# Will this change to a Trainium2 kernel pass its check?

The kernel runs 3 model parts in a row (mamba780, stable3, mt5d) on the 8 cores of one Trainium2 chip. It is written with Tile and Bass and kept as a source tree under src/, which a build step joins into one file. The check builds it, runs it in the instruction-level simulator with the race detector on, and compares the outputs with a reference. The source before the change passes.

## The change

~~~diff
--- /dev/null
+++ b/src/common/clock.py
@@ -0,0 +1,10 @@
+from src.common.arena import BF16
+COLUMNS = 256
+def warm(g, bank, count):
+    k, out = g.consts, g.arena.bank(bank)[:, :COLUMNS]
+    for _ in range(count):
+        g.nc.tensor.matmul(out, k.ident[:], k.ones32[:].bitcast(BF16), start=True, stop=True)
+    if count:
+        g.pe.up(g.nc.tensor.matmul(out, k.ident[:], k.ones32[:].bitcast(BF16), start=True, stop=True))
+        g.finished(k.ident, k.ones32, g.arena.pairs[bank // 2])
+
--- a/src/mamba780/finish.py
+++ b/src/mamba780/finish.py
@@ -2,10 +2,10 @@
 from src.common.arena import F32
 from src.mamba780 import config as c
 Act, Alu, Axis = mybir.ActivationFunctionType, mybir.AluOpType, mybir.AxisListType
-def finish(g, p):
+def finish(g, p, at):
     nc, k, pe, act, dve = g.nc, g.consts, g.pe, g.act, g.dve
     ps = g.arena.bank(0)[:, :c.OUT]
-    sq = dve.up(nc.vector.tensor_reduce(p.sq[:], p.every[:, :, c.OUT:].bitcast(F32).rearrange("p r c -> p (r c)"), Axis.X, Alu.add))
+    sq = at.arrived = dve.up(nc.vector.tensor_reduce(p.sq[:], p.every[:, :, c.OUT:].bitcast(F32).rearrange("p r c -> p (r c)"), Axis.X, Alu.add))
     nc.scalar.wait_ge(dve.sem, sq)
     log = act.up(nc.scalar.activation(p.sq_log[:], p.sq[:], Act.Ln, scale=1.0 / c.INNER, bias=k.eps5[:]))
     nc.scalar.wait_ge(act.sem, log)
--- a/src/mamba780/gate.py
+++ b/src/mamba780/gate.py
@@ -4,7 +4,7 @@
 def gate(g, p, at):
     nc, pe, act, dve = g.nc, g.pe, g.act, g.dve
     shape = [128, c.TILES, 128]
-    ps = g.arena.bank(5)[:, :c.OWN].rearrange("p (m t) -> p m t", m=c.TILES)
+    ps = g.arena.bank(3)[:, :c.OWN].rearrange("p (m t) -> p m t", m=c.TILES)
     nc.tensor.wait_ge(*at.w_z)
     for m in range(c.TILES):
         for kt in range(c.KT):
@@ -18,5 +18,5 @@
     sg = dve.up(nc.vector.scalar_tensor_tensor(p.sg[:], p.gate_tanh[:], 1.0, p.gate[:], Alu.add, Alu.mult))
     nc.vector.wait_ge(dve.sem, max(sg, at.vectors))
     at.sg = dve.up(nc.vector.tensor_tensor(p.sgo[:], p.sg[:], p.g_o.unsqueeze(2).to_broadcast(shape), Alu.mult))
-    g.finished(p.w_z, p.xt, p.gate, p.gate_tanh, p.sg, p.sgo, g.vectors.columns, p.rb, g.arena.pairs[2])
+    g.finished(p.w_z, p.xt, p.gate, p.gate_tanh, p.sg, p.sgo, g.vectors.columns, p.rb, g.arena.pairs[1])
 
--- a/src/mamba780/load.py
+++ b/src/mamba780/load.py
@@ -21,7 +21,7 @@
 def weights(g, p, ins, at, pid):
     u = ins["mamba780_w_u"].rearrange("(p k) c -> p k c", k=c.KT)
     at.w_pair = g.stream.load(p.w_pair, p.w_pair[:], u[:, :, c.INNER:])
+    at.w_z = g.stream.load(p.w_z, p.w_z[:], ins["mamba780_w_z"].rearrange("(p k) c -> p k c", k=c.KT))
     at.w_val = g.stream.load(p.w_val, p.w_val[:], u[:, :, bass.ds(pid * c.OWN, c.OWN)])
-    at.w_z = g.stream.load(p.w_z, p.w_z[:], ins["mamba780_w_z"].rearrange("(p k) c -> p k c", k=c.KT))
     at.w_o = g.stream.load(p.w_o, p.w_o[:], ins["mamba780_w_o"].rearrange("(j p) c -> p j c", p=128))
 
--- a/src/schedule.py
+++ b/src/schedule.py
@@ -2,6 +2,7 @@
 from concourse import mybir
 import concourse.bass as bass
 from src.common import consts
+from src.common.clock import warm
 from src.common.tables import EXP_TANH, LOG_EXP, switch
 from src.mamba780 import conv, decay, finish, gate, links, mix
 from src.mamba780 import load as m_load
@@ -28,48 +29,56 @@
         m_load.weights(g, m, ins, at, at.pid)
         at.rows = g.stream.vectors("rows", nc.sync, g.vectors.loads)
         g.stream.vectors("s_vectors", nc.sync, s_load.vectors(s, ins))
-        s_load.cache(g, s.k, ins["stable3_k_past"])
-        s_load.projections(g, s, ins)
+        s_load.cache(g, s.k[:3], ins["stable3_k_past"])
         switch(g, LOG_EXP)
         at.ready = consts.build(g)
         at.cleared = links.clear(g, m)
         masks.masks(g, s, at)
+        nc.tensor.wait_ge(g.pool.sem, at.ready["ones32"])
+        warm(g, 5, 14)
         conv.diagonals(g, m, at, range(3, 5), at.early, 7)
         m_norm.norm(g, m, at)
         decay.steps(g, m, at)
         switch(g, EXP_TANH)
         conv.diagonals(g, m, at, range(0, 3), at.late, 6)
         at.pair = conv.conv(g, m, at, m.w_pair, at.w_pair, (3, 2), (4, 5))
+        at.vectors = g.vectors.turn(g, at.rows, 7)
+        decay.fade(g, m, at)
+        gate.gate(g, m, at)
+        links.links(g, m, at)
         conv.skips(g, m, at)
-        decay.fade(g, m, at)
-        links.links(g, m, at)
         at.val = conv.conv(g, m, at, m.w_val, at.w_val, (0, 3), (6, 7))
         links.weighted(g, m, at)
-        at.vectors = g.vectors.turn(g, at.rows, 2)
-        gate.gate(g, m, at)
         mix.mix(g, m, at)
         mix.parts(g, m, at)
         switch(g, LOG_EXP)
     x.deal(m.every[:].bitcast(INT32), m.mine[:].bitcast(INT32), "R p S c -> S p R c")
     with g.section("turn a"):
-        turns.turn("ADADADADAD")
+        turns.turn("ADADAD", 0)
     with g.section("mamba out"):
-        finish.finish(g, m)
+        finish.finish(g, m, at)
+        nc.sync.wait_ge(g.dve.sem, at.arrived)
+        s_load.cache(g, s.k[:4], ins["stable3_k_past"], 3)
     x.gather(m.y0[:], m.y[:], "R p c -> S p R c")
     nc.gpsimd.dma_start(out=by_core(outs[0][:, :]), in_=m.y0[:])
     with g.section("turn b"):
-        turns.turn("ADADADADAD")
+        turns.turn("ADADAD", 2)
 def stable(g, m, s, t, at, x, ins, outs, turns):
     nc = g.nc
     with g.section("attention"):
         own = s_load.residual(g, s, m.y0, nc.gpsimd.partition_id())
         s_norm.stats(g, s, at, m.y0)
-        turns.turn("DA")
+        nc.sync.wait_ge(g.dve.sem, at.arrived)
+        s_load.cache(g, s.k, ins["stable3_k_past"], 4)
+        s_load.projections(g, s, ins)
+        turns.turn("DA", 2)
         s_norm.norm(g, s, at, m.y0)
-        turns.turn("ADA")
-        project.project(g, s, at, range(0, 2))
-        turns.turn("DADAD")
-        project.project(g, s, at, range(2, 5))
+        turns.turn("ADADADAD", 2)
+        project.project(g, s, at, range(0, 1))
+        turns.turn("DADA", 0)
+        project.project(g, s, at, range(1, 3))
+        turns.turn("DADA", 0)
+        project.project(g, s, at, range(3, 5))
         v_loads = s_load.cache(g, s.v[:5], ins["stable3_v_past"])
         nc.sync.wait_ge(g.pe.sem, at.h_read)
         s_load.head_weights(g, s, ins, at.pid)
@@ -77,13 +86,25 @@
         nc.sync.wait_ge(g.dve.sem, at.h)
         v_loads += s_load.cache(g, s.v, ins["stable3_v_past"], 5)
         values.clear(g, s, at)
-        project.keep_values(g, s, at)
-        project.turn(g, s, at)
+        project.turn(g, s, at, 0)
         queries.queries(g, s, at)
+        project.turn(g, s, at, 1)
+        project.product(g, s, at)
         softmax.new_scores(g, s, at)
+        scored = []
         for n in range(sc.THIRDS):
+            if n == 2:
+                scores.rows(g, s, at, 0, scored[0])
             scores.scores(g, s, at, turns, n)
-            softmax.softmax(g, s, at, n)
+            scored.append(at.scored)
+        softmax.powers(g, s, at, 0)
+        scores.rows(g, s, at, 1, scored[1])
+        softmax.weights(g, s, at, 0)
+        softmax.powers(g, s, at, 1)
+        scores.rows(g, s, at, 2, scored[2])
+        softmax.weights(g, s, at, 1)
+        softmax.powers(g, s, at, 2)
+        softmax.weights(g, s, at, 2)
         for n in range(sc.THIRDS):
             values.values(g, s, at, v_loads, n)
         values.new_weights(g, s, at)
@@ -117,9 +138,6 @@
         own_attention.scores(g, t, at)
         own_attention.mix(g, t, at)
     x.gather(every1, t.mix[:], "R p t -> S p R t")
-    with g.section("rest out"):
-        out.out(g, s, s.y_rest, s.x_rest, s.wo_rest, 2, sc.REST_OUT)
-    x.gather(t.rests[:], s.y_rest[:], "R p c -> S p R c")
     with g.section("cross attention"):
         halves = add_out.add_out(g, t, at, t.every1, t.wo, t.x, t.x1)
         t_norm.norm(g, t, at, t.x1, 1, halves)
@@ -134,6 +152,9 @@
         cross_attention.softmax(g, t, at)
         cross_attention.mix(g, t, at)
     x.gather(every2, t.cmix[:], "R p t -> S p R t")
+    with g.section("rest out"):
+        out.out(g, s, s.y_rest, s.x_rest, s.wo_rest, 2, sc.REST_OUT)
+    x.gather(t.rests[:], s.y_rest[:], "R p c -> S p R c")
     with g.section("forward"):
         halves = add_out.add_out(g, t, at, t.every2, t.wco, t.x1, t.x2)
         for half in halves:
@@ -154,7 +175,7 @@
     x.gather(t.last[:], t.y[:], "R p c -> S p R c")
     nc.sync.dma_start(out=by_core(outs[2][:, :]), in_=t.last[:])
 def run(g, m, s, t, x, ins, outs):
-    at = SimpleNamespace(pb={}, st={}, diag={})
+    at = SimpleNamespace(pb={}, st={}, diag={}, powers={})
     m.g_o = g.vectors.add(ins["mamba780_g_o"])
     t.gains = [g.vectors.add(ins["mt5d_" + name]) for name in ("g_a", "g_c", "g_m")]
     turns = keys.Keys(g, s)
--- a/src/stable3/keys.py
+++ b/src/stable3/keys.py
@@ -1,9 +1,10 @@
 from src.common.arena import BF16
+from src.common.clock import warm
 from src.stable3 import config as c
 class Keys:
     def __init__(self, g, p):
         self.g, self.p, self.count, self.free, self.turned, self.open = g, p, 0, [None, None], {}, None
-    def turn(self, engines):
+    def turn(self, engines, warm_bank=None):
         g = self.g
         nc, pe, act, dve = g.nc, g.pe, g.act, g.dve
         if self.open is not g.open:
@@ -19,6 +20,8 @@
             for i in range(8):
                 last = nc.tensor.transpose(ps[:, 128 * i:128 * i + 128], flat[:, 128 * i:128 * i + 128], g.consts.ident[:])
             done = pe.up(last)
+            if warm_bank is not None:
+                warm(g, warm_bank, 2)
             count, engine, copy = (act, nc.scalar, nc.scalar.copy) if letter == "A" else (dve, nc.vector, nc.vector.tensor_copy)
             engine.wait_ge(pe.sem, done)
             self.free[side] = self.turned[letter] = count.sem, count.up(copy(flat, ps))
--- a/src/stable3/norm.py
+++ b/src/stable3/norm.py
@@ -7,7 +7,7 @@
     x = y0[:].rearrange("p r c -> p (r c)")
     at.sin = pool.up(nc.gpsimd.tensor_scalar(p.turn[:, 1, :c.ROT], p.turn[:, 1, :c.ROT], -1.0, None, Alu.mult))
     at.gain = pool.up(nc.gpsimd.tensor_copy(p.gain[:], p.gb[:]))
-    sums = dve.up(nc.vector.tensor_reduce(p.sums[:], x.rearrange("p (i c) -> p i c", i=3), Axis.X, Alu.add))
+    sums = at.arrived = dve.up(nc.vector.tensor_reduce(p.sums[:], x.rearrange("p (i c) -> p i c", i=3), Axis.X, Alu.add))
     nc.vector.wait_ge(dve.sem, sums)
     mean = dve.up(nc.vector.scalar_tensor_tensor(p.sums[:], p.sums[:], 1.0, p.weights[:], Alu.mult, Alu.mult, accum_out=p.mean[:]))
     nc.scalar.wait_ge(dve.sem, mean)
@@ -29,7 +29,7 @@
     nc.tensor.wait_ge(dve.sem, at.h)
     nc.vector.wait_ge(pool.sem, at.gain)
     nc.scalar.wait_ge(pool.sem, at.gain)
-    for bank, tiles in ((0, range(0, 7)), (1, range(7, 13)), (5, range(13, c.KT))):
+    for bank, tiles in ((0, range(0, 6)), (1, range(6, 14)), (5, range(14, c.KT))):
         ps = g.arena.bank(bank, BF16)
         for i, kt in enumerate(tiles):
             turned = nc.tensor.transpose(ps[:, 128 * i:128 * i + 128], p.h[:, kt::c.KT], k.ident[:])
--- a/src/stable3/plan.py
+++ b/src/stable3/plan.py
@@ -17,8 +17,8 @@
             ("gb", [128, 2, c.KT], BF16), ("gain", [128, 2, c.KT], F32), ("turn", [c.B, 2, 2 * c.ROT], BF16),
             ("sums", [128, 3], F32), ("weights", [128, 3], F32), ("mean", [128, 1], F32), ("sq", [128, 2], F32), ("var", [128, 1], F32),
             ("log", [128, 1], F32), ("rstd", [128, 1], F32),
-            ("ht", [128, c.KT, c.B], BF16), ("qk", [c.B, 2, c.HEADS, c.HEAD], F32), ("swap", [c.B, 2, c.HEADS, 2, c.ROT], F32),
-            ("q", [c.B, c.OWN], BF16), ("v_new", [c.B, c.OWN], BF16), ("s_new", [c.B, c.HEADS], F32),
+            ("ht", [128, c.KT, c.B], BF16), ("qk", [c.B, 2, c.OWN], BF16), ("straight", [c.B, 2, c.HEADS, 2 * c.ROT], F32), ("swap", [c.B, 2, c.HEADS, 2, c.ROT], F32),
+            ("v_new", [c.B, c.OWN], BF16), ("s_new", [c.B, c.HEADS], F32),
             ("qt", [c.HEAD, c.B, c.HEADS], BF16), ("shift", [c.HEAD, 320], BF16),
             ("new", [128, c.THIRDS], F32), ("top", [128, c.THIRDS], F32), ("shift_by", [128, c.THIRDS], F32), ("total", [128, c.THIRDS], F32),
             ("p_new", [128, c.THIRDS], F32), ("inverse", [128, c.THIRDS], F32),
--- a/src/stable3/project.py
+++ b/src/stable3/project.py
@@ -13,35 +13,33 @@
                                     start=kt == 0, stop=kt == c.KT - 1)
     at.qkv = pe.up(last)
     g.finished(p.ht, *p.w[groups.start:groups.stop], *g.arena.pairs[1:3])
-def keep_values(g, p, at):
-    nc, pe, act = g.nc, g.pe, g.act
+def turn(g, p, at, i):
+    nc, pe, act, dve = g.nc, g.pe, g.act, g.dve
+    ps = g.arena.bank(2 + i)[:c.B, :c.OWN].rearrange("p (h e) -> p h e", h=c.HEADS)
+    out = p.qk[:, i].rearrange("p (h e) -> p h e", h=c.HEADS)
+    nc.vector.wait_ge(pe.sem, at.qkv)
+    nc.vector.wait_ge(g.pool.sem, at.sin)
+    shape = [c.B, c.HEADS, 2 * c.ROT]
+    dve.up(nc.vector.tensor_tensor(p.straight[:, i], ps[:, :, :2 * c.ROT], p.turn[:, 0, :].unsqueeze(1).to_broadcast(shape), Alu.mult))
+    for s in range(2):
+        sin = p.turn[:, 1, c.ROT * s:c.ROT * (s + 1)].unsqueeze(1).to_broadcast([c.B, c.HEADS, c.ROT])
+        crossed = dve.up(nc.vector.tensor_tensor(p.swap[:, i, :, s, :], ps[:, :, c.ROT * (1 - s):c.ROT * (2 - s)], sin, Alu.mult))
+    plain = dve.up(nc.vector.tensor_copy(out[:, :, 2 * c.ROT:], ps[:, :, 2 * c.ROT:]))
+    nc.vector.wait_ge(dve.sem, crossed)
+    at.turned = dve.up(nc.vector.tensor_tensor(out[:, :, :2 * c.ROT], p.straight[:, i], p.swap[:, i].rearrange("p h s r -> p h (s r)"), Alu.add))
+    g.finished(p.qk, p.turn, p.straight, p.swap, g.arena.pairs[1])
+def product(g, p, at):
+    nc, pe, act, dve = g.nc, g.pe, g.act, g.dve
     nc.scalar.wait_ge(pe.sem, at.qkv)
     act.up(nc.scalar.copy(p.v_new[:], g.arena.bank(4)[:c.B, :c.OWN]))
-    g.finished(p.v_new, g.arena.pairs[2])
-def turn(g, p, at):
-    nc, pe, act, dve = g.nc, g.pe, g.act, g.dve
-    both = g.arena.pairs[1][:c.B].rearrange("p (s x) -> p s x", s=2)[:, :, :c.OWN].rearrange("p s (h e) -> p s h e", h=c.HEADS)
-    nc.vector.wait_ge(pe.sem, at.qkv)
-    shape = [c.B, 2, c.HEADS, 2 * c.ROT]
-    straight = dve.up(nc.vector.tensor_tensor(p.qk[:, :, :, :2 * c.ROT], both[:, :, :, :2 * c.ROT], p.turn[:, 0, :].unsqueeze(1).unsqueeze(1).to_broadcast(shape), Alu.mult))
-    nc.vector.wait_ge(g.pool.sem, at.sin)
-    for s in range(2):
-        other = both[:, :, :, c.ROT * (1 - s):c.ROT * (2 - s)]
-        sin = p.turn[:, 1, c.ROT * s:c.ROT * (s + 1)].unsqueeze(1).unsqueeze(1).to_broadcast([c.B, 2, c.HEADS, c.ROT])
-        crossed = dve.up(nc.vector.tensor_tensor(p.swap[:, :, :, s, :], other, sin, Alu.mult))
-    plain = dve.up(nc.vector.tensor_copy(p.qk[:, :, :, 2 * c.ROT:], both[:, :, :, 2 * c.ROT:]))
-    nc.vector.wait_ge(dve.sem, crossed)
-    turned = p.qk[:, :, :, :2 * c.ROT]
-    added = dve.up(nc.vector.tensor_tensor(turned, turned, p.swap[:].rearrange("p i h s r -> p i h (s r)"), Alu.add))
-    nc.vector.wait_ge(dve.sem, added)
-    at.q = dve.up(nc.vector.tensor_copy(p.q[:], p.qk[:, 0].rearrange("p h e -> p (h e)")))
-    product = dve.up(nc.vector.tensor_tensor(p.product[:], p.qk[:, 0], p.qk[:, 1], Alu.mult))
-    nc.vector.wait_ge(dve.sem, product)
+    nc.vector.wait_ge(dve.sem, at.turned)
+    both = dve.up(nc.vector.tensor_tensor(p.product[:].rearrange("p h e -> p (h e)"), p.qk[:, 0], p.qk[:, 1], Alu.mult))
+    nc.vector.wait_ge(dve.sem, both)
     summed = dve.up(nc.vector.tensor_reduce(p.s_new[:], p.product[:], Axis.X, Alu.add))
     nc.vector.wait_ge(dve.sem, summed)
     shape = [c.B, 2, 16, 2]
     new = p.s_new[:].rearrange("p (a l) -> p a l", a=2).unsqueeze(2).to_broadcast(shape)
     for q in range(2):
         at.s_spread = dve.up(nc.vector.tensor_tensor(p.s_spread[:, q], p.by_seq[:, q].unsqueeze(1).unsqueeze(3).to_broadcast(shape), new, Alu.mult))
-    g.finished(p.qk, p.turn, p.swap, p.q, p.product, p.s_new, p.s_spread, p.by_seq, g.arena.pairs[1])
+    g.finished(p.v_new, p.qk, p.product, p.s_new, p.s_spread, p.by_seq, g.arena.pairs[2])
 
--- a/src/stable3/queries.py
+++ b/src/stable3/queries.py
@@ -3,9 +3,9 @@
 def queries(g, p, at):
     nc, k, pe, act, dve = g.nc, g.consts, g.pe, g.act, g.dve
     ps = g.arena.bank(5, BF16)[:c.HEAD, :c.HEADS * c.B]
-    nc.tensor.wait_ge(dve.sem, at.q)
+    nc.tensor.wait_ge(dve.sem, at.turned)
     for h in range(c.HEADS):
-        last = nc.tensor.transpose(ps[:, c.B * h:c.B * h + c.B], p.q[:, c.HEAD * h:c.HEAD * h + c.HEAD], k.ident[:c.B, :c.B])
+        last = nc.tensor.transpose(ps[:, c.B * h:c.B * h + c.B], p.qk[:, 0, c.HEAD * h:c.HEAD * h + c.HEAD], k.ident[:c.B, :c.B])
     done = pe.up(last)
     nc.vector.wait_ge(pe.sem, done)
     qt = dve.up(nc.vector.tensor_copy(p.qt[:], ps.rearrange("p (h b) -> p b h", h=c.HEADS)))
@@ -21,5 +21,5 @@
         engine.wait_ge(pe.sem, done)
         free[side] = count.sem, count.up(copy(p.qb[:, i].rearrange("p m x -> p (m x)"), out))
     at.qb = free
-    g.finished(p.q, p.qt, p.shift, p.qb, k.ident, g.arena.pairs[0], g.arena.pairs[2])
+    g.finished(p.qk, p.qt, p.shift, p.qb, k.ident, g.arena.pairs[0], g.arena.pairs[2])
 
--- a/src/stable3/scores.py
+++ b/src/stable3/scores.py
@@ -17,10 +17,14 @@
                                     start=(i % 8, j) == (0, 0), stop=(i % 8, j) == (7, 4), skip_group_check=True)
             done += count
     at.scored = pe.up(last)
-    nc.vector.wait_ge(pe.sem, at.scored)
+    g.finished(p.qb, *p.k[2 * n:2 * n + 2], banks)
+def rows(g, p, at, n, scored):
+    nc, pe, dve = g.nc, g.pe, g.dve
+    banks = g.arena.pairs[(1, 0, 1)[n]]
+    nc.vector.wait_ge(pe.sem, scored)
     for quarter in range(4):
         quad = slice(32 * quarter, 32 * quarter + 32)
         src = banks[quad, :].rearrange("p (i s x l) -> p x s i l", s=c.LOW, x=4, l=2)[:, quarter]
         at.st[n] = dve.up(nc.vector.transpose(p.st[quad, n, :], src))
-    g.finished(p.qb, p.st, *p.k[2 * n:2 * n + 2], banks)
+    g.finished(p.st, banks)
 
--- a/src/stable3/softmax.py
+++ b/src/stable3/softmax.py
@@ -11,8 +11,8 @@
     nc.scalar.wait_ge(pe.sem, done)
     at.new = act.up(nc.scalar.copy(p.new[:], ps))
     g.finished(p.s_spread, p.third, p.new, p.by_side, p.mask, g.arena.pairs[0])
-def softmax(g, p, at, n):
-    nc, act, dve, pool = g.nc, g.act, g.dve, g.pool
+def powers(g, p, at, n):
+    nc, act, dve = g.nc, g.act, g.dve
     one = slice(n, n + 1)
     nc.vector.wait_ge(dve.sem, max(at.st[n], at.mask))
     nc.vector.wait_ge(act.sem, at.new)
@@ -22,8 +22,12 @@
     shift = dve.up(nc.vector.tensor_scalar(p.shift_by[:, one], p.top[:, one], -c.SCALE, None, Alu.mult))
     nc.scalar.wait_ge(dve.sem, shift)
     act.up(nc.scalar.activation(p.e[:, n, :], p.st[:, n, :], Act.Exp, bias=p.shift_by[:, one], scale=c.SCALE, accum_out=p.total[:, one]))
-    powers = act.up(nc.scalar.activation(p.p_new[:, one], p.new[:, one], Act.Exp, bias=p.shift_by[:, one], scale=c.SCALE))
-    nc.vector.wait_ge(act.sem, powers)
+    at.powers[n] = act.up(nc.scalar.activation(p.p_new[:, one], p.new[:, one], Act.Exp, bias=p.shift_by[:, one], scale=c.SCALE))
+    g.finished(p.top, p.st, p.mask, p.shift_by, p.e, p.total, p.p_new, p.new)
+def weights(g, p, at, n):
+    nc, act, dve, pool = g.nc, g.act, g.dve, g.pool
+    one = slice(n, n + 1)
+    nc.vector.wait_ge(act.sem, at.powers[n])
     total = dve.up(nc.vector.tensor_tensor(p.total[:, one], p.total[:, one], p.p_new[:, one], Alu.add))
     nc.vector.wait_ge(dve.sem, total)
     inverse = dve.up(nc.vector.reciprocal(p.inverse[:, one], p.total[:, one]))
@@ -35,5 +39,5 @@
     for quarter in range(4):
         quad = slice(32 * quarter, 32 * quarter + 32)
         at.pb[n] = dve.up(nc.vector.transpose(p.pb[quad, n, :, :, 2 * quarter:2 * quarter + 2], p.p[quad, n, :].rearrange("p (s x) -> p s x", s=c.LOW)))
-    g.finished(p.top, p.st, p.mask, p.shift_by, p.e, p.total, p.p_new, p.inverse, p.p, p.pb, p.new)
+    g.finished(p.e, p.total, p.p_new, p.inverse, p.p, p.pb)
 
~~~

## Review

The diff splits the one call s_load.cache(g, s.k, ...) into three calls, with [:3], then [:4] from 3, then from 4, and moves s_load.projections behind them. What do cache and projections in src/stable3/load.py do with the slice and the start, and with which waits?

~~~text
$ cat -n src/stable3/load.py | sed -n '1,60p'
1	import concourse.bass as bass
2	from src.stable3 import config as c
3	def vectors(p, ins):
4	    def get(name):
5	        return ins["stable3_" + name]
6	    loads = [(p.gb, p.gb[:, i, :], get(name).rearrange("(p k) -> p k", k=c.KT)) for i, name in enumerate(("g_a", "b_a"))]
7	    for i, name in enumerate(("cos", "sin")):
8	        for s in range(2):
9	            loads.append((p.turn, p.turn[:, i, c.ROT * s:c.ROT * (s + 1)], get(name)[0:1, :].to_broadcast([c.B, c.ROT])))
10	    return loads
11	def projections(g, p, ins):
12	    for i, tile in enumerate(p.w):
13	        for j, name in enumerate(("w_q", "w_k", "w_v")):
14	            rows = ins["stable3_" + name].rearrange("(p k) c -> p k c", k=c.KT)[:, c.GROUP * i:c.GROUP * (i + 1), :]
15	            g.stream.load(tile, tile[:, j], rows)
16	def cache(g, tiles, source, start=0):
17	    tickets = []
18	    for first in range(c.IN_TILE * start, c.IN_TILE * len(tiles), c.IN_LOAD):
19	        tile, at = tiles[first // c.IN_TILE][:].rearrange("p (m x) -> p m x", x=c.ROW), first % c.IN_TILE
20	        rows = source[2 * first:2 * (first + c.IN_LOAD)].rearrange("(m q) h (hi lo) e -> (q h hi) m (lo e)", q=2, lo=c.LOW)
21	        tickets.append(g.stream.load(tiles[first // c.IN_TILE], tile[:, at:at + c.IN_LOAD, :], rows))
22	    return tickets
23	def head_weights(g, p, ins, pid):
24	    rows = ins["stable3_w_o"].rearrange("(k p) c -> p k c", p=c.HEAD)
25	    g.stream.load(p.wo_head, p.wo_head[:], rows[:, :, bass.ds(pid * c.HEAD_OUT, c.HEAD_OUT)])
26	def rest_weights(g, p, ins, pid):
27	    rows = ins["stable3_w_o"].rearrange("(k p) c -> p k c", p=c.HEAD)
28	    g.stream.load(p.wo_rest, p.wo_rest[:, :, :c.MID_OUT], rows[:, :, bass.ds(pid * c.MID_OUT + 768, c.MID_OUT)])
29	    g.stream.load(p.wo_rest, p.wo_rest[:, :, c.MID_OUT:], rows[:, :, bass.ds(pid * c.TAIL_OUT + c.INNER, c.TAIL_OUT)])
30	def residual(g, p, y0, pid):
31	    flat = y0[32:].rearrange("p r c -> p (r c)")
32	    return g.stream.vectors("s_own", g.nc.gpsimd, [
33	        (p.x_head, p.x_head[:], flat[:, bass.ds(pid * c.HEAD_OUT, c.HEAD_OUT)]),
34	        (p.x_rest, p.x_rest[:, :c.MID_OUT], flat[:, bass.ds(pid * c.MID_OUT + 768, c.MID_OUT)]),
35	        (p.x_rest, p.x_rest[:, c.MID_OUT:], flat[:, bass.ds(pid * c.TAIL_OUT, c.TAIL_OUT)]),
36	    ], y0)
~~~

Lines 16-22 show that cache covers IN_TILE*start up to IN_TILE*len(tiles), so 0-3, 3-4 and 4-end meet without gap or overlap, and lines 11-15 load each projection tile through g.stream.load with no wait of their own. Which file defines load and vectors of g.stream, finished and the section class?

~~~text
$ grep -rnE '^class |def (load|vectors|turn|add|finished|section|up|bank|claim|release|build|norm|stats|switch|clear|cache)\b|stream\.(load|vectors)|\.finished\(|Keys\(|turns\.' src/common
src/common/section.py:1:class Count:
src/common/section.py:4:    def up(self, instruction):
src/common/section.py:8:class Program:
src/common/section.py:13:    def section(self, name):
src/common/section.py:15:    def finished(self, *tensors):
src/common/section.py:19:class Section:
src/common/arena.py:5:class Region:
src/common/arena.py:21:class Arena:
src/common/arena.py:29:    def bank(self, i, dtype=F32):
src/common/stream.py:2:class Stream:
src/common/stream.py:9:    def load(self, tensor, out, source):
src/common/stream.py:19:    def vectors(self, name, engine, loads, *sources):
src/common/tables.py:2:def switch(g, name):
src/common/consts.py:4:class Consts:
src/common/consts.py:17:def build(program):
src/common/consts.py:28:    program.finished(*k.tensors)
src/common/vectors.py:3:class Vectors:
src/common/vectors.py:8:    def add(self, source):
src/common/vectors.py:14:    def turn(self, g, ticket, bank):
src/common/vectors.py:21:        g.finished(self.rows, self.columns, g.consts.ident, g.arena.pairs[bank // 2])
src/common/exchange.py:2:class Exchange:
~~~

The grep placed load and vectors at src/common/stream.py:9 and 19, finished and Section at src/common/section.py:15 and 19. The load order of w_z and w_val, of cache and of projections now differs. In src/common/stream.py, which queue takes a load, how many semaphores do loads rotate over, and what does the engine wait for before it reuses one?

~~~text
$ cat -n src/common/stream.py | sed -n '1,40p'
1	DEPTH = 8
2	class Stream:
3	    def __init__(self, tc):
4	        self.tc, self.nc = tc, tc.nc
5	        self.ring = [tc.alloc_semaphore(f"load{i}") for i in range(DEPTH)]
6	        self.counts, self.issued, self.done = [0] * DEPTH, 0, None
7	    def enter(self, done):
8	        self.counts, self.done = [0] * DEPTH, done
9	    def load(self, tensor, out, source):
10	        slot = self.issued % DEPTH
11	        sem = self.ring[slot]
12	        if self.counts[slot]:
13	            self.nc.sync.wait_ge(sem, self.counts[slot])
14	        self.nc.sync.dma_start(out=out, in_=source).then_inc(sem, 16)
15	        self.issued += 1
16	        self.counts[slot] += 16
17	        self.done[(sem, self.counts[slot])] = [tensor[:]]
18	        return sem, self.counts[slot]
19	    def vectors(self, name, engine, loads, *sources):
20	        sem, count = self.tc.alloc_semaphore(name), 16 * len(loads)
21	        for _, out, source in loads:
22	            engine.dma_start(out=out, in_=source).then_inc(sem, 16)
23	        self.done[(sem, count)] = [t[:] for t in {id(t): t for t in [*sources, *(t for t, _, _ in loads)]}.values()]
24	        return sem, count
~~~

Lines 1-18 show that every load is issued on nc.sync, that 8 semaphores rotate, that a reuse waits for the slot's earlier count, and that enter sets the counts to zero. What do Section and finished in src/common/section.py do with the done table and the tiles named in finished?

~~~text
$ cat -n src/common/section.py | sed -n '1,60p'
1	class Count:
2	    def __init__(self, tc, name):
3	        self.sem, self.n = tc.alloc_semaphore(name), 0
4	    def up(self, instruction):
5	        instruction.then_inc(self.sem, 1)
6	        self.n += 1
7	        return self.n
8	class Program:
9	    def __init__(self, tc, arena, consts, vectors, stream):
10	        self.tc, self.nc, self.arena, self.consts, self.vectors, self.stream = tc, tc.nc, arena, consts, vectors, stream
11	        self.pe, self.act, self.dve, self.pool = (Count(tc, n) for n in ("pe", "act", "dve", "pool"))
12	        self.open = None
13	    def section(self, name):
14	        return Section(self, name)
15	    def finished(self, *tensors):
16	        for count in (self.pe, self.act, self.dve, self.pool):
17	            if count.n:
18	                self.open.done.setdefault((count.sem, count.n), []).extend(t[:] for t in tensors)
19	class Section:
20	    def __init__(self, program, name):
21	        self.program, self.done = program, {}
22	        self.guard = program.tc.tile_critical(name=name, done=self.done)
23	    def __enter__(self):
24	        p = self.program
25	        for count in (p.pe, p.act, p.dve, p.pool):
26	            count.n = 0
27	        p.open = self
28	        p.stream.enter(self.done)
29	        self.guard.__enter__()
30	        return self
31	    def __exit__(self, *error):
32	        self.program.open = None
33	        return self.guard.__exit__(*error)
~~~

Lines 15-33 show that finished files its tiles in done under the current counts and that each section resets the four counters; what tile_critical makes of done was not shown. Hazard one: the diff now issues k loads inside the attention section itself, where their tickets are dropped. In src/stable3/keys.py, which k tile does each turn touch, and which wait, if any, orders it behind the load?

~~~text
$ cat -n src/stable3/keys.py | sed -n '1,45p'
1	from src.common.arena import BF16
2	from src.stable3 import config as c
3	class Keys:
4	    def __init__(self, g, p):
5	        self.g, self.p, self.count, self.free, self.turned, self.open = g, p, 0, [None, None], {}, None
6	    def turn(self, engines):
7	        g = self.g
8	        nc, pe, act, dve = g.nc, g.pe, g.act, g.dve
9	        if self.open is not g.open:
10	            self.open, self.free, self.turned = g.open, [None, None], {}
11	        start = self.count // c.TURNS
12	        for letter in engines:
13	            tile, at = self.p.k[self.count // c.TURNS], self.count % c.TURNS
14	            flat = tile[:, 1024 * at:1024 * at + 1024]
15	            side = self.count % 2
16	            ps = g.arena.bank(6 + side, BF16)
17	            if self.free[side]:
18	                nc.tensor.wait_ge(*self.free[side])
19	            for i in range(8):
20	                last = nc.tensor.transpose(ps[:, 128 * i:128 * i + 128], flat[:, 128 * i:128 * i + 128], g.consts.ident[:])
21	            done = pe.up(last)
22	            count, engine, copy = (act, nc.scalar, nc.scalar.copy) if letter == "A" else (dve, nc.vector, nc.vector.tensor_copy)
23	            engine.wait_ge(pe.sem, done)
24	            self.free[side] = self.turned[letter] = count.sem, count.up(copy(flat, ps))
25	            self.count += 1
26	        g.finished(g.consts.ident, g.arena.pairs[3], *self.p.k[start:-(-self.count // c.TURNS)])
~~~

Lines 12-26 show that turn number count reads and rewrites p.k[count // c.TURNS], and its waits are free[side] and pe alone, not a load ticket. Whether a turn in the attention section reaches k[4] depends on TURNS and on turns elsewhere. What are TURNS, IN_TILE and IN_LOAD, and which lines under src/stable3 call turn?

~~~text
$ grep -rnE '\b(TURNS|IN_TILE|IN_LOAD|THIRDS|GROUP|KT|OWN|HEAD|HEADS|B|ROW|LOW|ROT) *=|c\.TURNS|IN_TILE|turns\.turn\(|THIRDS\)|"k|"w\b|p\.w\b|\.k\b|s\.w\b|p\.k =|p\.w =' src/stable3
src/stable3/config.py:1:B = 96
src/stable3/config.py:5:KT = D // 128
src/stable3/config.py:6:GROUP = 4
src/stable3/config.py:7:HEADS = 4
src/stable3/config.py:8:HEAD = 80
src/stable3/config.py:9:ROT = 10
src/stable3/config.py:10:LOW = 8
src/stable3/config.py:11:ROW = HEAD * LOW
src/stable3/config.py:12:OWN = HEADS * HEAD
src/stable3/config.py:20:IN_TILE = 8
src/stable3/config.py:21:IN_LOAD = 4
src/stable3/config.py:22:TURNS = IN_TILE * ROW // 1024
src/stable3/values.py:29:        if pair % c.IN_LOAD == 0:
src/stable3/values.py:31:        tile = p.v[pair // c.IN_TILE]
src/stable3/values.py:33:            first, edge = c.ROW * (pair % c.IN_TILE) + c.HEAD * s, (pair % c.IN_LOAD, s) == (c.IN_LOAD - 1, c.LOW - 1)
src/stable3/project.py:10:        tile = p.w[kt // c.GROUP]
src/stable3/project.py:15:    g.finished(p.ht, *p.w[groups.start:groups.stop], *g.arena.pairs[1:3])
src/stable3/plan.py:9:        self.k = [keys.take(f"s_k{i}", [128, c.IN_TILE * c.ROW], BF16) for i in range(c.PAIRS // c.IN_TILE)]
src/stable3/plan.py:10:        self.v = [values.take(f"s_v{i}", [128, c.IN_TILE * c.ROW], BF16) for i in range(c.PAIRS // c.IN_TILE)]
src/stable3/scores.py:13:        tile, done = p.k[pair // c.IN_TILE], 0
src/stable3/scores.py:15:            count, chunk, col = len(shifts), 128 * (5 * (pair % c.IN_TILE) + j), 64 * i + 8 * first
src/stable3/scores.py:25:    g.finished(p.qb, p.st, *p.k[2 * n:2 * n + 2], banks)
src/stable3/load.py:12:    for i, tile in enumerate(p.w):
src/stable3/load.py:18:    for first in range(c.IN_TILE * start, c.IN_TILE * len(tiles), c.IN_LOAD):
src/stable3/load.py:19:        tile, at = tiles[first // c.IN_TILE][:].rearrange("p (m x) -> p m x", x=c.ROW), first % c.IN_TILE
src/stable3/load.py:21:        tickets.append(g.stream.load(tiles[first // c.IN_TILE], tile[:, at:at + c.IN_LOAD, :], rows))
src/stable3/keys.py:11:        start = self.count // c.TURNS
src/stable3/keys.py:13:            tile, at = self.p.k[self.count // c.TURNS], self.count % c.TURNS
src/stable3/keys.py:26:        g.finished(g.consts.ident, g.arena.pairs[3], *self.p.k[start:-(-self.count // c.TURNS)])
~~~

TURNS is 8*640/1024 = 5, and no turn call lies under src/stable3. The diff's turns before "ADADADAD", 6 + 6 + 2 = 14, plus 8 reach number 21, while 20 and 21 divided by 5 give k[4], loaded in the section of that call. Does tile_critical in lib/concourse order accesses inside a section, or only at its edges?

~~~text
$ grep -rnE 'tile_critical|class .*Critical|critical.*done|done.*critical' lib/concourse
(library or docs, not printed)
~~~

The grep pointed to lib/concourse/tile_rust.pyi at 297 to 302, 673 and, for the definition, 849. The k[4] hazard and the same one for the w tiles turn on the rules there. What does the stub say about ordering within the body and the meaning of done?

~~~text
$ cat -n lib/concourse/tile_rust.pyi | sed -n '845,922p'
(library or docs, not printed)
~~~

The stub shows done as a table from a semaphore and a count to access patterns, and does not state the ordering inside a body. What do the pages in docs/ say of tile_critical: who orders accesses within it, and what done grants to the sections after it?

~~~text
$ grep -rnE 'tile_critical|done=' docs
(library or docs, not printed)
~~~

The grep pointed to docs/trainium-docs/programming-models/02-tile.md lines 118 to 160, where line 118 says that Tile places no waits from one instruction of a section body to another, even on one engine. Line 149 says that with done the ordering is shared. Does that sharing cover a load and a reader in the same body, and what starts a section's access to a tile?

~~~text
$ cat -n docs/trainium-docs/programming-models/02-tile.md | sed -n '116,166p'
(library or docs, not printed)
~~~

Lines 118 and 153 show that, with done=, Tile holds an instruction of a body until prior work on its tensors is over, and makes code after the section wait for a listed tile's value where that code depends on what the body did with the tile; the order of a load and its reader in one body is left to the kernel. So k[4] under turns 20 and 21, and the w tiles under project, are the kernel's to order in the attention section. Which waits does the tensor engine have in src/, and is any of them on a load ticket of k or w?

~~~text
$ grep -rnE 'tensor\.wait_ge|barrier|\.ring\b|drain|engine\.wait_ge\(\*|at\.w_|at\.k_|wait_critical' src
src/stable3/norm.py:29:    nc.tensor.wait_ge(dve.sem, at.h)
src/stable3/queries.py:6:    nc.tensor.wait_ge(dve.sem, at.q)
src/stable3/queries.py:12:    nc.tensor.wait_ge(dve.sem, qt)
src/stable3/queries.py:18:            nc.tensor.wait_ge(*free[side])
src/stable3/values.py:16:    nc.tensor.wait_ge(dve.sem, spread)
src/stable3/values.py:26:    nc.tensor.wait_ge(dve.sem, at.pb[n])
src/stable3/values.py:30:            nc.tensor.wait_ge(*tickets[pair // c.IN_LOAD])
src/stable3/values.py:42:    nc.tensor.wait_ge(dve.sem, at.new_diag)
src/stable3/project.py:7:        nc.tensor.wait_ge(dve.sem, at.ht_dve)
src/stable3/project.py:8:        nc.tensor.wait_ge(act.sem, at.ht_act)
src/stable3/scores.py:6:        nc.tensor.wait_ge(*ready)
src/stable3/scores.py:8:        nc.tensor.wait_ge(g.act.sem, at.new)
src/stable3/scores.py:10:        nc.tensor.wait_ge(dve.sem, at.st[0])
src/stable3/softmax.py:8:    nc.tensor.wait_ge(dve.sem, at.s_spread)
src/stable3/softmax.py:9:    nc.tensor.wait_ge(*at.qb[0])
src/stable3/keys.py:18:                nc.tensor.wait_ge(*self.free[side])
src/mamba780/mix.py:8:    nc.tensor.wait_ge(dve.sem, at.skip)
src/mamba780/mix.py:9:    nc.tensor.wait_ge(dve.sem, at.vd)
src/mamba780/mix.py:24:    nc.tensor.wait_ge(*at.w_o)
src/mamba780/mix.py:25:    nc.tensor.wait_ge(dve.sem, at.mg)
src/mamba780/mix.py:35:    nc.tensor.wait_ge(act.sem, at.m2)
src/mamba780/norm.py:7:    nc.tensor.wait_ge(pool.sem, at.ready["ident"])
src/mamba780/norm.py:8:    nc.tensor.wait_ge(*at.x)
src/mamba780/norm.py:29:    nc.tensor.wait_ge(dve.sem, diag)
src/mamba780/decay.py:7:    nc.tensor.wait_ge(dve.sem, at.xt)
src/mamba780/decay.py:30:    nc.tensor.wait_ge(dve.sem, at.adt_up)
src/mamba780/links.py:14:    nc.tensor.wait_ge(dve.sem, at.pair)
src/mamba780/links.py:25:    nc.tensor.wait_ge(dve.sem, at.val)
src/mamba780/gate.py:8:    nc.tensor.wait_ge(*at.w_z)
src/mamba780/conv.py:8:    nc.tensor.wait_ge(g.pool.sem, at.ready["ident"])
src/mamba780/conv.py:9:    nc.tensor.wait_ge(*ticket)
src/mamba780/conv.py:37:    nc.tensor.wait_ge(*ready)
src/mamba780/conv.py:45:    nc.tensor.wait_ge(dve.sem, wide)
src/mamba780/conv.py:46:    nc.tensor.wait_ge(*at.diag[first + n - 1])
src/mamba780/conv.py:47:    nc.tensor.wait_ge(g.pool.sem, at.cleared)
src/mamba780/load.py:23:    at.w_pair = g.stream.load(p.w_pair, p.w_pair[:], u[:, :, c.INNER:])
src/mamba780/load.py:24:    at.w_val = g.stream.load(p.w_val, p.w_val[:], u[:, :, bass.ds(pid * c.OWN, c.OWN)])
src/mamba780/load.py:25:    at.w_z = g.stream.load(p.w_z, p.w_z[:], ins["mamba780_w_z"].rearrange("(p k) c -> p k c", k=c.KT))
src/mamba780/load.py:26:    at.w_o = g.stream.load(p.w_o, p.w_o[:], ins["mamba780_w_o"].rearrange("(j p) c -> p j c", p=128))
src/schedule.py:42:        at.pair = conv.conv(g, m, at, m.w_pair, at.w_pair, (3, 2), (4, 5))
(59 lines in all)
~~~

The 40 of 59 printed lines show every match under src/stable3: project.py:7-8, norm.py:29 and keys.py:18 wait on dve, act or free, and none on a k or w load. The cut hides later lines of schedule.py and files after it. Does the simulator report such a read through the race detector, or as an unwritten read first?

~~~text
$ grep -rnE '[Rr]ace detect|detect_race|[Uu]ninitiali[sz]ed|unwritten|never written|before it is written' docs
(library or docs, not printed)
~~~

Whether an unwritten read would be reported first stays open. The weight lies on k[4] and the w tiles, whose loads now share one section body with their readers and have no printed wait on the tensor engine. PSUM banks were not opened and stay open. What does the check report for the changed kernel?

## Verdict

1. The change moves the load of k[3] to "mamba out", and those of k[4], k[5] and all w tiles into "attention"; cache's ranges (load.py:18) meet without gap or overlap.
2. Before, these loads lay in an earlier section. With done= (section.py:22), Tile holds an instruction of a body until prior work on its tensors is over (02-tile.md:153), and places no waits from one instruction of the body to another (line 118).
3. k[3] stays ordered: loaded in "mamba out", and read from turn 15 on, in "attention". TURNS is 8*640/1024 = 5.
4. k[4] fires: 6 + 6 + 2 turns precede "ADADADAD", which covers numbers 14 to 21. Turns 20 and 21 give k[4] (keys.py:13), loaded earlier in the same body. The tickets are dropped; keys.py:18 and 23 wait on free and pe, and norm.py:29 waits on dve. Turns 22 to 29 touch k[4] and k[5] likewise.
5. w fires likewise: load.py:15 drops its tickets, and project.py:7-8 wait for ht alone. Ring waits (stream.py:13) hold nc.sync, not the tensor engine.
6. Semaphores: at.arrived is set and awaited inside one section each time, so the reset at section.py:25-26 does no harm.
7. Open: the new banks of gate, warm and vectors.turn, and whether an unwritten read is reported before the race. The greatest risk is step 4, DMA write against transpose read with nothing between them: likely a data race.

Forecast: data race.

## The check

~~~text
tile_stack_mamba780_stable3_mt5d.py: 43 modules, 1515 lines
E   concourse.bass_interp.WorkerRaceCondition: Worker process crashed during simulation: 1 (exit code 1), 2 (exit code 1), 3 (exit code 1), 4 (exit code 1), 5 (exit code 1), 6 (exit code 1), 7 (exit code 1), 8 (exit code 1)
E   Worker 1 raised bass_rust.RaceCondition: Single-core race (core 0)
E   READ(timed_kernel/s_k4_159) without proper synchronization with prior op WRITE(timed_kernel/s_k4_159) that updates load4 to 32, but this READ only waited on load4 >= 16. The prior op is SDMA packets on HWDGE queue of SP (qSPDynamicHW) engines 0,1,2,3,4,5,6,7,8,9,10,11,12,13,14,15 (#25 on engine 0).
E   Prior Instruction I-986 :  SP DMACopy wait:S[load4]>=16 out=[dt.bfloat16@timed_kernel/s_k4_159_set:[[5120, 128], [640, 4], [1, 640]]] in=[dt.bfloat16@stable3_k_past_set+2621440:[[640, 128], [81920, 4], [1, 640]]] queue=qSPDynamicHW mode=Copy oob_is_err=True cce_op=AluOpType.bypass single_packet=False ant_dge_precooked=True  update:S[load4]+=16 layer=timed_kernel
E   Current Instruction I-1176 :  PE Matmult wait:S[act]>=51 out=[dt.bfloat16@pair3_set:[[2048, 128], [1, 128]]] in=[dt.bfloat16@timed_kernel/ident_94_set:[[128, 128], [1, 128]], dt.bfloat16@timed_kernel/s_k4_159_set:[[5120, 128], [1, 128]]] start_tensor_calc=True stop_tensor_calc=True is_transpose=True tile_size=(128, 128) tile_position=(0, 0)  layer=timed_kernel
E   Prior WRITE AP: PhysicalAccessPattern(ap=[[5120, 128], [640, 4], [1, 640]], offset=0, dtype=dt.bfloat16, dynamic_ap_info=None, memref='timed_kernel/s_k4_159', memsetref='timed_kernel/s_k4_159_set', shape_register=None, bass_ap=None)
E   Current READ AP: PhysicalAccessPattern(ap=[[5120, 128], [1, 128]], offset=0, dtype=dt.bfloat16, dynamic_ap_info=None, memref='timed_kernel/s_k4_159', memsetref='timed_kernel/s_k4_159_set', shape_register=None, bass_ap=None)
E   Shadow view of prior WRITE:623
E   Shadow view of current READ:807
E   Prior Instruction Traceback:
E     File "test_sim_stack_mamba780_stable3_mt5d.py", line 1161, in test_tile_stack_mamba780_stable3_mt5d
E       _rtest()
E     File "test_sim_stack_mamba780_stable3_mt5d.py", line 867, in test_tile_stack_mamba780_stable3_mt5d
E       _ret = tile_stack_mamba780_stable3_mt5d_kernel(tc, ins, outs)
E     File "src/main.py:33, in tile_stack_mamba780_stable3_mt5d_kernel
E       schedule__run(g, m, s, t, common_exchange__Exchange(cc), ins, outs)
E     File "src/schedule.py:183, in schedule__run
E       schedule__stable(g, m, s, t, at, x, ins, outs, turns)
E     File "src/schedule.py:72, in schedule__stable
E       stable3_load__cache(g, s.k, ins["stable3_k_past"], 4)
E     File "src/stable3/load.py:21, in stable3_load__cache
E       tickets.append(g.stream.load(tiles[first // stable3_config__IN_TILE], tile[:, at:at + stable3_config__IN_LOAD, :], rows))
E     File "src/common/stream.py:14, in load
E       self.nc.sync.dma_start(out=out, in_=source).then_inc(sem, 16)
E   Current Instruction Traceback:
E     File "test_sim_stack_mamba780_stable3_mt5d.py", line 1161, in test_tile_stack_mamba780_stable3_mt5d
E       _rtest()
E     File "test_sim_stack_mamba780_stable3_mt5d.py", line 867, in test_tile_stack_mamba780_stable3_mt5d
E       _ret = tile_stack_mamba780_stable3_mt5d_kernel(tc, ins, outs)
E     File "src/main.py:33, in tile_stack_mamba780_stable3_mt5d_kernel
E       schedule__run(g, m, s, t, common_exchange__Exchange(cc), ins, outs)
E     File "src/schedule.py:183, in schedule__run
E       schedule__stable(g, m, s, t, at, x, ins, outs, turns)
E     File "src/schedule.py:76, in schedule__stable
E       turns.turn("ADADADAD", 2)
E     File "src/stable3/keys.py:21, in turn
E       last = nc.tensor.transpose(ps[:, 128 * i:128 * i + 128], flat[:, 128 * i:128 * i + 128], g.consts.ident[:])
E   caused by RuntimeError: in instruction I-1176: OpDebugInfo(OpDebugInfoData { op_name: None, tensorizer_id: None, filename: Some("tile_stack_mamba780_stable3_mt5d.py"), lineno: Some(936), bass_funcname: Some("stable3_keys__Keys.turn"), kernel_name: Some("test_tile_stack_mamba780_stable3_mt5d:timed_kernel"), 
E   (The other workers' errors are in this exception's `raised`, and on stderr.)
1 failed
~~~

## Finding the cause

The output answers: a RaceCondition on s_k4, written by the load of schedule.py:72, read by the turn of schedule.py:76, with load4 needing 32 while 16 had been awaited. The w tiles were not named by it. In src/stable3/project.py, where in the loop over groups is each w tile first read, and what waits stand before it?

~~~text
$ cat -n src/stable3/project.py | sed -n '1,46p'
1	from concourse import mybir
2	from src.stable3 import config as c
3	Act, Alu, Axis = mybir.ActivationFunctionType, mybir.AluOpType, mybir.AxisListType
4	def project(g, p, at, groups):
5	    nc, pe, act, dve = g.nc, g.pe, g.act, g.dve
6	    if 0 in groups:
7	        nc.tensor.wait_ge(dve.sem, at.ht_dve)
8	        nc.tensor.wait_ge(act.sem, at.ht_act)
9	    for kt in range(c.GROUP * groups.start, c.GROUP * groups.stop):
10	        tile = p.w[kt // c.GROUP]
11	        for i in range(3):
12	            last = nc.tensor.matmul(g.arena.bank(2 + i)[:c.B, :c.OWN], p.ht[:, kt, :], tile[:, i, kt % c.GROUP, :],
13	                                    start=kt == 0, stop=kt == c.KT - 1)
14	    at.qkv = pe.up(last)
15	    g.finished(p.ht, *p.w[groups.start:groups.stop], *g.arena.pairs[1:3])
16	def turn(g, p, at, i):
17	    nc, pe, act, dve = g.nc, g.pe, g.act, g.dve
18	    ps = g.arena.bank(2 + i)[:c.B, :c.OWN].rearrange("p (h e) -> p h e", h=c.HEADS)
19	    out = p.qk[:, i].rearrange("p (h e) -> p h e", h=c.HEADS)
20	    nc.vector.wait_ge(pe.sem, at.qkv)
21	    nc.vector.wait_ge(g.pool.sem, at.sin)
22	    shape = [c.B, c.HEADS, 2 * c.ROT]
23	    dve.up(nc.vector.tensor_tensor(p.straight[:, i], ps[:, :, :2 * c.ROT], p.turn[:, 0, :].unsqueeze(1).to_broadcast(shape), Alu.mult))
24	    for s in range(2):
25	        sin = p.turn[:, 1, c.ROT * s:c.ROT * (s + 1)].unsqueeze(1).to_broadcast([c.B, c.HEADS, c.ROT])
26	        crossed = dve.up(nc.vector.tensor_tensor(p.swap[:, i, :, s, :], ps[:, :, c.ROT * (1 - s):c.ROT * (2 - s)], sin, Alu.mult))
27	    plain = dve.up(nc.vector.tensor_copy(out[:, :, 2 * c.ROT:], ps[:, :, 2 * c.ROT:]))
28	    nc.vector.wait_ge(dve.sem, crossed)
29	    at.turned = dve.up(nc.vector.tensor_tensor(out[:, :, :2 * c.ROT], p.straight[:, i], p.swap[:, i].rearrange("p h s r -> p h (s r)"), Alu.add))
30	    g.finished(p.qk, p.turn, p.straight, p.swap, g.arena.pairs[1])
31	def product(g, p, at):
32	    nc, pe, act, dve = g.nc, g.pe, g.act, g.dve
33	    nc.scalar.wait_ge(pe.sem, at.qkv)
34	    act.up(nc.scalar.copy(p.v_new[:], g.arena.bank(4)[:c.B, :c.OWN]))
35	    nc.vector.wait_ge(dve.sem, at.turned)
36	    both = dve.up(nc.vector.tensor_tensor(p.product[:].rearrange("p h e -> p (h e)"), p.qk[:, 0], p.qk[:, 1], Alu.mult))
37	    nc.vector.wait_ge(dve.sem, both)
38	    summed = dve.up(nc.vector.tensor_reduce(p.s_new[:], p.product[:], Axis.X, Alu.add))
39	    nc.vector.wait_ge(dve.sem, summed)
40	    shape = [c.B, 2, 16, 2]
41	    new = p.s_new[:].rearrange("p (a l) -> p a l", a=2).unsqueeze(2).to_broadcast(shape)
42	    for q in range(2):
43	        at.s_spread = dve.up(nc.vector.tensor_tensor(p.s_spread[:, q], p.by_seq[:, q].unsqueeze(1).unsqueeze(3).to_broadcast(shape), new, Alu.mult))
44	    g.finished(p.v_new, p.qk, p.product, p.s_new, p.s_spread, p.by_seq, g.arena.pairs[2])
~~~

The traceback of the failed check placed the load at schedule.py:72 and the reader at schedule.py:76, in one section. A ticket counts from the entry of its own section. Which lines of src/schedule.py run between those two?

~~~text
$ cat -n src/schedule.py | sed -n '22,100p'
22	def mamba(g, m, s, at, x, ins, outs, turns):
23	    nc = g.nc
24	    with g.section("mamba in"):
25	        at.x = g.stream.vectors("m_x", nc.scalar, [(m.x, m.x[:], ins["mamba780_x"][:, :])])
26	        at.early = g.stream.vectors("m_early", nc.scalar, m_load.early(m, ins))
27	        at.pid = nc.sync.partition_id()
28	        at.late = g.stream.vectors("m_late", nc.sync, m_load.late(m, ins, at.pid))
29	        m_load.weights(g, m, ins, at, at.pid)
30	        at.rows = g.stream.vectors("rows", nc.sync, g.vectors.loads)
31	        g.stream.vectors("s_vectors", nc.sync, s_load.vectors(s, ins))
32	        s_load.cache(g, s.k[:3], ins["stable3_k_past"])
33	        switch(g, LOG_EXP)
34	        at.ready = consts.build(g)
35	        at.cleared = links.clear(g, m)
36	        masks.masks(g, s, at)
37	        nc.tensor.wait_ge(g.pool.sem, at.ready["ones32"])
38	        warm(g, 5, 14)
39	        conv.diagonals(g, m, at, range(3, 5), at.early, 7)
40	        m_norm.norm(g, m, at)
41	        decay.steps(g, m, at)
42	        switch(g, EXP_TANH)
43	        conv.diagonals(g, m, at, range(0, 3), at.late, 6)
44	        at.pair = conv.conv(g, m, at, m.w_pair, at.w_pair, (3, 2), (4, 5))
45	        at.vectors = g.vectors.turn(g, at.rows, 7)
46	        decay.fade(g, m, at)
47	        gate.gate(g, m, at)
48	        links.links(g, m, at)
49	        conv.skips(g, m, at)
50	        at.val = conv.conv(g, m, at, m.w_val, at.w_val, (0, 3), (6, 7))
51	        links.weighted(g, m, at)
52	        mix.mix(g, m, at)
53	        mix.parts(g, m, at)
54	        switch(g, LOG_EXP)
55	    x.deal(m.every[:].bitcast(INT32), m.mine[:].bitcast(INT32), "R p S c -> S p R c")
56	    with g.section("turn a"):
57	        turns.turn("ADADAD", 0)
58	    with g.section("mamba out"):
59	        finish.finish(g, m, at)
60	        nc.sync.wait_ge(g.dve.sem, at.arrived)
61	        s_load.cache(g, s.k[:4], ins["stable3_k_past"], 3)
62	    x.gather(m.y0[:], m.y[:], "R p c -> S p R c")
63	    nc.gpsimd.dma_start(out=by_core(outs[0][:, :]), in_=m.y0[:])
64	    with g.section("turn b"):
65	        turns.turn("ADADAD", 2)
66	def stable(g, m, s, t, at, x, ins, outs, turns):
67	    nc = g.nc
68	    with g.section("attention"):
69	        own = s_load.residual(g, s, m.y0, nc.gpsimd.partition_id())
70	        s_norm.stats(g, s, at, m.y0)
71	        nc.sync.wait_ge(g.dve.sem, at.arrived)
72	        s_load.cache(g, s.k, ins["stable3_k_past"], 4)
73	        s_load.projections(g, s, ins)
74	        turns.turn("DA", 2)
75	        s_norm.norm(g, s, at, m.y0)
76	        turns.turn("ADADADAD", 2)
77	        project.project(g, s, at, range(0, 1))
78	        turns.turn("DADA", 0)
79	        project.project(g, s, at, range(1, 3))
80	        turns.turn("DADA", 0)
81	        project.project(g, s, at, range(3, 5))
82	        v_loads = s_load.cache(g, s.v[:5], ins["stable3_v_past"])
83	        nc.sync.wait_ge(g.pe.sem, at.h_read)
84	        s_load.head_weights(g, s, ins, at.pid)
85	        nc.sync.wait_ge(*own)
86	        nc.sync.wait_ge(g.dve.sem, at.h)
87	        v_loads += s_load.cache(g, s.v, ins["stable3_v_past"], 5)
88	        values.clear(g, s, at)
89	        project.turn(g, s, at, 0)
90	        queries.queries(g, s, at)
91	        project.turn(g, s, at, 1)
92	        project.product(g, s, at)
93	        softmax.new_scores(g, s, at)
94	        scored = []
95	        for n in range(sc.THIRDS):
96	            if n == 2:
97	                scores.rows(g, s, at, 0, scored[0])
98	            scores.scores(g, s, at, turns, n)
99	            scored.append(at.scored)
100	        softmax.powers(g, s, at, 0)
~~~

Lines 71 to 81 show both loads, the turns and the project calls in one section with no tensor-engine wait on a load between; project.py:10-13 reads p.w[kt // GROUP] first at the head of each group. Deferred rows are the next risk. Which banks and waits does src/stable3/scores.py use now?

~~~text
$ cat -n src/stable3/scores.py | sed -n '1,40p'
1	from src.stable3 import config as c
2	def scores(g, p, at, keys, n):
3	    nc, pe, dve = g.nc, g.pe, g.dve
4	    banks = g.arena.pairs[(1, 0, 1)[n]]
5	    for ready in [*at.qb, *keys.turned.values()]:
6	        nc.tensor.wait_ge(*ready)
7	    if n == 1:
8	        nc.tensor.wait_ge(g.act.sem, at.new)
9	    elif n == 2:
10	        nc.tensor.wait_ge(dve.sem, at.st[0])
11	    for i in range(c.IN_THIRD):
12	        pair = c.IN_THIRD * n + i
13	        tile, done = p.k[pair // c.IN_TILE], 0
14	        for j, (first, shifts) in enumerate(c.CUTS):
15	            count, chunk, col = len(shifts), 128 * (5 * (pair % c.IN_TILE) + j), 64 * i + 8 * first
16	            last = nc.tensor.matmul(banks[:, col:col + 8 * count], tile[:, chunk:chunk + 128], p.qb[:, done:done + count, pair, :],
17	                                    start=(i % 8, j) == (0, 0), stop=(i % 8, j) == (7, 4), skip_group_check=True)
18	            done += count
19	    at.scored = pe.up(last)
20	    g.finished(p.qb, *p.k[2 * n:2 * n + 2], banks)
21	def rows(g, p, at, n, scored):
22	    nc, pe, dve = g.nc, g.pe, g.dve
23	    banks = g.arena.pairs[(1, 0, 1)[n]]
24	    nc.vector.wait_ge(pe.sem, scored)
25	    for quarter in range(4):
26	        quad = slice(32 * quarter, 32 * quarter + 32)
27	        src = banks[quad, :].rearrange("p (i s x l) -> p x s i l", s=c.LOW, x=4, l=2)[:, quarter]
28	        at.st[n] = dve.up(nc.vector.transpose(p.st[quad, n, :], src))
29	    g.finished(p.st, banks)
~~~

A ticket holds the semaphore and the count of its load (stream.py:18); values.py:30 already waits on tickets of a cache call. How does src/stable3/values.py index its tickets per load, and which PSUM banks does values write while rows 2 may still read pair 1?

~~~text
$ cat -n src/stable3/values.py | sed -n '1,60p'
1	from concourse import mybir
2	from src.stable3 import config as c
3	Alu = mybir.AluOpType
4	def clear(g, p, at):
5	    nc, pe, pool = g.nc, g.pe, g.pool
6	    nc.gpsimd.wait_ge(pe.sem, at.qkv)
7	    at.pb_zero = pool.up(nc.gpsimd.memset(p.pb[:], 0.0))
8	    pool.up(nc.gpsimd.memset(p.every[:, 32 * c.B:], 0.0))
9	    g.finished(p.pb, p.every)
10	def new_weights(g, p, at):
11	    nc, k, pe, dve = g.nc, g.consts, g.pe, g.dve
12	    shape = [128, c.THIRDS, 32]
13	    nc.vector.wait_ge(dve.sem, at.p_new)
14	    pairs = p.by_pair[:].rearrange("p i q -> p (i q)").unsqueeze(1).to_broadcast(shape)
15	    spread = dve.up(nc.vector.tensor_tensor(p.p_spread[:], pairs, p.p_new[:].unsqueeze(2).to_broadcast(shape), Alu.mult))
16	    nc.tensor.wait_ge(dve.sem, spread)
17	    ps = g.arena.bank(1)[:c.B, :c.HEADS]
18	    done = pe.up(nc.tensor.matmul(ps, p.p_spread[:].rearrange("p n i -> p (n i)"), p.by_head[:].rearrange("p a l -> p (a l)"), start=True, stop=True))
19	    nc.vector.wait_ge(pe.sem, done)
20	    shape = [c.B, c.HEADS, c.B]
21	    at.new_diag = dve.up(nc.vector.tensor_tensor(p.new_diag[:], k.ident32[:c.B, :c.B].unsqueeze(1).to_broadcast(shape), ps.unsqueeze(2).to_broadcast(shape), Alu.mult))
22	    g.finished(p.p_spread, p.by_pair, p.p_new, p.by_head, p.new_diag, k.ident32, g.arena.pairs[0])
23	def values(g, p, at, tickets, n):
24	    nc, pe, dve = g.nc, g.pe, g.dve
25	    mix = g.arena.bank(5)[:, :c.HEADS * c.B].rearrange("p (h b) -> p b h", h=c.HEADS)
26	    nc.tensor.wait_ge(dve.sem, at.pb[n])
27	    for i in range(c.IN_THIRD):
28	        pair = c.IN_THIRD * n + i
29	        if pair % c.IN_LOAD == 0:
30	            nc.tensor.wait_ge(*tickets[pair // c.IN_LOAD])
31	        tile = p.v[pair // c.IN_TILE]
32	        for s in range(c.LOW):
33	            first, edge = c.ROW * (pair % c.IN_TILE) + c.HEAD * s, (pair % c.IN_LOAD, s) == (c.IN_LOAD - 1, c.LOW - 1)
34	            cols = c.HEAD if edge else 128
35	            last = nc.tensor.matmul(mix[:cols, 2 * pair:2 * pair + 2, :], tile[:, first:first + cols], p.pb[:, n, s, i, :],
36	                                    start=(pair, s) == (0, 0), stop=False, skip_group_check=True)
37	    pe.up(last)
38	    g.finished(p.pb, *p.v[2 * n:2 * n + 2], g.arena.pairs[2])
39	def finish(g, p, at):
40	    nc, pe, act, dve = g.nc, g.pe, g.act, g.dve
41	    mix = g.arena.bank(5)[:c.HEAD, :c.HEADS * c.B].rearrange("p (h b) -> p h b", h=c.HEADS)
42	    nc.tensor.wait_ge(dve.sem, at.new_diag)
43	    for h in range(c.HEADS):
44	        last = nc.tensor.matmul(mix[:, h, :], p.v_new[:, c.HEAD * h:c.HEAD * h + c.HEAD], p.new_diag[:, h, :], start=False, stop=h == 3, skip_group_check=True)
45	    done = pe.up(last)
46	    nc.vector.wait_ge(pe.sem, done)
47	    dve.up(nc.vector.tensor_copy(p.mix[:], mix))
48	    g.finished(p.v_new, p.new_diag, p.mix, g.arena.pairs[2])
~~~

scores.py and values.py answer: tickets go by pair // IN_LOAD, values writes bank 5, and new_weights writes bank 1 after at.p_new, so neither touches pair 1. In "attention", the turns with warm bank 0 follow norm's transposes into bank 0. In src/stable3/norm.py, which engines copy the banks out, and do at.ht_dve and at.ht_act cover them?

~~~text
$ cat -n src/stable3/norm.py | sed -n '1,50p'
1	from concourse import mybir
2	from src.common.arena import BF16
3	from src.stable3 import config as c
4	Act, Alu, Axis = mybir.ActivationFunctionType, mybir.AluOpType, mybir.AxisListType
5	def stats(g, p, at, y0):
6	    nc, k, act, dve, pool = g.nc, g.consts, g.act, g.dve, g.pool
7	    x = y0[:].rearrange("p r c -> p (r c)")
8	    at.sin = pool.up(nc.gpsimd.tensor_scalar(p.turn[:, 1, :c.ROT], p.turn[:, 1, :c.ROT], -1.0, None, Alu.mult))
9	    at.gain = pool.up(nc.gpsimd.tensor_copy(p.gain[:], p.gb[:]))
10	    sums = at.arrived = dve.up(nc.vector.tensor_reduce(p.sums[:], x.rearrange("p (i c) -> p i c", i=3), Axis.X, Alu.add))
11	    nc.vector.wait_ge(dve.sem, sums)
12	    mean = dve.up(nc.vector.scalar_tensor_tensor(p.sums[:], p.sums[:], 1.0, p.weights[:], Alu.mult, Alu.mult, accum_out=p.mean[:]))
13	    nc.scalar.wait_ge(dve.sem, mean)
14	    for i, span in enumerate((slice(0, c.REPEAT), slice(c.REPEAT, c.INNER))):
15	        squares = act.up(nc.scalar.activation(p.h[:, span], x[:, span], Act.Square, bias=p.mean[:], accum_out=p.sq[:, i:i + 1]))
16	    nc.vector.wait_ge(act.sem, squares)
17	    var = dve.up(nc.vector.scalar_tensor_tensor(p.var[:], p.sq[:, 0:1], 2.0, p.sq[:, 1:2], Alu.mult, Alu.add))
18	    nc.scalar.wait_ge(dve.sem, var)
19	    log = act.up(nc.scalar.activation(p.log[:], p.var[:], Act.Ln, scale=1.0 / c.D, bias=k.eps6[:]))
20	    nc.scalar.wait_ge(act.sem, log)
21	    at.rstd = act.up(nc.scalar.activation(p.rstd[:], p.log[:], Act.Exp, scale=-0.5))
22	    g.finished(y0, p.sums, p.weights, p.mean, p.h, p.sq, p.var, p.log, p.rstd, p.turn, p.gain, p.gb, k.eps6)
23	def norm(g, p, at, y0):
24	    nc, k, pe, act, dve, pool = g.nc, g.consts, g.pe, g.act, g.dve, g.pool
25	    x = y0[:].rearrange("p r c -> p (r c)")
26	    nc.vector.wait_ge(act.sem, at.rstd)
27	    for out, cols in ((slice(0, c.INNER), slice(0, c.INNER)), (slice(c.INNER, c.D), slice(0, c.REPEAT))):
28	        at.h = dve.up(nc.vector.tensor_scalar(p.h[:, out], x[:, cols], p.mean[:], p.rstd[:], Alu.add, Alu.mult))
29	    nc.tensor.wait_ge(dve.sem, at.h)
30	    nc.vector.wait_ge(pool.sem, at.gain)
31	    nc.scalar.wait_ge(pool.sem, at.gain)
32	    for bank, tiles in ((0, range(0, 6)), (1, range(6, 14)), (5, range(14, c.KT))):
33	        ps = g.arena.bank(bank, BF16)
34	        for i, kt in enumerate(tiles):
35	            turned = nc.tensor.transpose(ps[:, 128 * i:128 * i + 128], p.h[:, kt::c.KT], k.ident[:])
36	        at.h_read = pe.up(turned)
37	        (nc.scalar if bank == 1 else nc.vector).wait_ge(pe.sem, at.h_read)
38	        for i, kt in enumerate(tiles):
39	            src, gain, bias = ps[:, 128 * i + 32:128 * i + 128], p.gain[:, 0, kt:kt + 1], p.gain[:, 1, kt:kt + 1]
40	            if bank == 1:
41	                at.ht_act = act.up(nc.scalar.activation(p.ht[:, kt, :], src, Act.Identity, scale=gain, bias=bias))
42	            else:
43	                at.ht_dve = dve.up(nc.vector.tensor_scalar(p.ht[:, kt, :], src, gain, bias, Alu.mult, Alu.add))
44	    g.finished(y0, p.mean, p.h, p.rstd, p.gain, p.ht, k.ident, g.arena.pairs[0], g.arena.pairs[2])
~~~

A new field can hand the tickets from the loads to the turns and to project. Which lines of src/ already use the names at.w, at.keys, loads, Keys or h_read, so that no name is taken twice, and where is projections called?

~~~text
$ grep -rnE 'at\.(w|keys|k_loads|w_loads)\b|Keys\(|\.loads\b|h_read|projections\(|\.tickets|SimpleNamespace\(' src
src/stable3/norm.py:36:        at.h_read = pe.up(turned)
src/stable3/norm.py:37:        (nc.scalar if bank == 1 else nc.vector).wait_ge(pe.sem, at.h_read)
src/stable3/load.py:11:def projections(g, p, ins):
src/schedule.py:30:        at.rows = g.stream.vectors("rows", nc.sync, g.vectors.loads)
src/schedule.py:73:        s_load.projections(g, s, ins)
src/schedule.py:83:        nc.sync.wait_ge(g.pe.sem, at.h_read)
src/schedule.py:137:        own_attention.projections(g, t, at)
src/schedule.py:178:    at = SimpleNamespace(pb={}, st={}, diag={}, powers={})
src/schedule.py:181:    turns = keys.Keys(g, s)
src/common/vectors.py:7:        self.used, self.loads = 0, []
src/common/vectors.py:12:        self.loads.append((self.rows, self.rows[first:first + n, :], source.rearrange("(k p) -> k p", p=128)))
src/mt5d/own_attention.py:6:def projections(g, p, at):
~~~

norm.py:37-43 answers: vector copies banks 0 and 5, scalar bank 1, and project.py:7-8 waits for the last count of each before warm on bank 0. The attribute names .tickets and at.w_loads are free, and schedule.py:73 is the call of the stable3 projections. Does a wait on the load tickets before the turns and before each w group let the kernel pass?

The message names WRITE s_k4, the load of schedule.py:72 that takes load4 to 32, and READ s_k4, the transpose of keys.py:21 called at schedule.py:76, which had awaited load4 >= 16 alone. The change moved the loads of k[4], k[5] and w from "mamba in" into "attention". With done=, Tile holds an instruction of a body until prior work on its tensors is over, but places no waits from one instruction of the body to another. With TURNS = 5, the turns before schedule.py:76 number 6 + 6 + 2 = 14, so turns 20 and 21 read k[4], while the tickets of schedule.py:72 are dropped. project.py:10-12 reads w in the same body, and load.py:15 drops those tickets too. Schedule.py:72 and 73 set both off.

~~~diff
--- a/src/schedule.py
+++ b/src/schedule.py
@@ -69,8 +69,8 @@
         own = s_load.residual(g, s, m.y0, nc.gpsimd.partition_id())
         s_norm.stats(g, s, at, m.y0)
         nc.sync.wait_ge(g.dve.sem, at.arrived)
-        s_load.cache(g, s.k, ins["stable3_k_past"], 4)
-        s_load.projections(g, s, ins)
+        turns.tickets = dict(enumerate(s_load.cache(g, s.k, ins["stable3_k_past"], 4), 4 * sc.IN_TILE // sc.IN_LOAD))
+        s_load.projections(g, s, ins, at)
         turns.turn("DA", 2)
         s_norm.norm(g, s, at, m.y0)
         turns.turn("ADADADAD", 2)
--- a/src/stable3/keys.py
+++ b/src/stable3/keys.py
@@ -4,6 +4,7 @@
 class Keys:
     def __init__(self, g, p):
         self.g, self.p, self.count, self.free, self.turned, self.open = g, p, 0, [None, None], {}, None
+        self.tickets = {}
     def turn(self, engines, warm_bank=None):
         g = self.g
         nc, pe, act, dve = g.nc, g.pe, g.act, g.dve
@@ -15,6 +16,9 @@
             flat = tile[:, 1024 * at:1024 * at + 1024]
             side = self.count % 2
             ps = g.arena.bank(6 + side, BF16)
+            ticket = self.tickets.pop((1024 * (self.count + 1) - 1) // (c.ROW * c.IN_LOAD), None)
+            if ticket:
+                nc.tensor.wait_ge(*ticket)
             if self.free[side]:
                 nc.tensor.wait_ge(*self.free[side])
             for i in range(8):
--- a/src/stable3/load.py
+++ b/src/stable3/load.py
@@ -8,11 +8,12 @@
         for s in range(2):
             loads.append((p.turn, p.turn[:, i, c.ROT * s:c.ROT * (s + 1)], get(name)[0:1, :].to_broadcast([c.B, c.ROT])))
     return loads
-def projections(g, p, ins):
+def projections(g, p, ins, at):
+    at.w_loads = []
     for i, tile in enumerate(p.w):
         for j, name in enumerate(("w_q", "w_k", "w_v")):
             rows = ins["stable3_" + name].rearrange("(p k) c -> p k c", k=c.KT)[:, c.GROUP * i:c.GROUP * (i + 1), :]
-            g.stream.load(tile, tile[:, j], rows)
+            at.w_loads.append(g.stream.load(tile, tile[:, j], rows))
 def cache(g, tiles, source, start=0):
     tickets = []
     for first in range(c.IN_TILE * start, c.IN_TILE * len(tiles), c.IN_LOAD):
--- a/src/stable3/project.py
+++ b/src/stable3/project.py
@@ -9,6 +9,8 @@
     for kt in range(c.GROUP * groups.start, c.GROUP * groups.stop):
         tile = p.w[kt // c.GROUP]
         for i in range(3):
+            if kt % c.GROUP == 0:
+                nc.tensor.wait_ge(*at.w_loads[3 * (kt // c.GROUP) + i])
             last = nc.tensor.matmul(g.arena.bank(2 + i)[:c.B, :c.OWN], p.ht[:, kt, :], tile[:, i, kt % c.GROUP, :],
                                     start=kt == 0, stop=kt == c.KT - 1)
     at.qkv = pe.up(last)
~~~

The kernel should build, the race on s_k4 should be gone and no race on the w tiles should follow. Turns 20, 22, 25 and 27 wait for loads 8, 9, 10 and 11 of the key cache, and each w group waits for its three loads. The check likely passes, unless a later section holds a further fault.

~~~text
tile_stack_mamba780_stable3_mt5d.py: 43 modules, 1522 lines
Relative error of output 0 in the simulator: 3.768e-03
Relative error of output 1 in the simulator: 4.822e-03
Relative error of output 2 in the simulator: 7.794e-03
1 passed
~~~

The fix was run again with one part left out at a time (lines of the changed kernel):
- src/schedule.py:72: needed; without it: E   TypeError: stable3_load__projections() missing 1 required positional argument: 'at'
- src/stable3/keys.py:7: needed; without it: E   AttributeError: 'stable3_keys__Keys' object has no attribute 'tickets'
- src/stable3/keys.py:18: needed; without it: E   concourse.bass_interp.WorkerRaceCondition: Worker process crashed during simulation: 1 (exit code 1), 2 (exit code 1), 3 (exit code 1), 4 (exit code 1), 5 (exit code 1), 6 (exit code 1), 7 (exit c
- src/stable3/load.py:11: needed; without it: E   TypeError: stable3_load__projections() takes 3 positional arguments but 4 were given
- src/stable3/load.py:15: needed; without it: E   IndexError: list index out of range
- src/stable3/project.py:12: needed; without it: E   concourse.bass_interp.WorkerRaceCondition: Worker process crashed during simulation: 1 (exit code 1), 2 (exit code 1), 3 (exit code 1), 4 (exit code 1), 5 (exit code 1), 6 (exit code 1), 7 (exit c

## Why

The change moves the loads of s_k4, s_k5 and the stable3 w tiles into "attention", whose turns and project read them with no load ticket awaited on the tensor engine. By 02-tile.md, Tile puts no waits among the instructions of a tile_critical body. The RaceCondition sets the read of s_k4 under schedule.py:76 against the load of schedule.py:72: load4 due at 32, only 16 awaited. With ticket waits in keys.py and project.py the kernel passed. Leaving out either brought a WorkerRaceCondition whose cut message names no tile, so the runs do not isolate s_k5 or a single w tile.

In these runs, key tiles loaded in a section before that of their turns held without a ticket wait, while s_k4, once loaded and turned in one section, raced without that wait and held with it.

Read before the verdict: src/stable3/load.py:1-60, src/common/stream.py:1-40, src/common/section.py:1-60, src/stable3/keys.py:1-45, lib/concourse/tile_rust.pyi:845-922, docs/trainium-docs/programming-models/02-tile.md:116-166.
